# Will this change to a Trainium2 kernel pass its check?

The kernel runs 4 model parts in a row (aimv2, gmlpb, mamba370, rnnt) on the 8 cores of one Trainium2 chip. It is written with Tile and Bass and kept as a source tree under src/, which a build step joins into one file. The check builds it, runs it in the instruction-level simulator with the race detector on, and compares the outputs with a reference. The source before the change passes.

## The change

~~~diff
--- a/src/aimv2/dense.py
+++ b/src/aimv2/dense.py
@@ -1,6 +1,7 @@
 from src.aimv2.down import first_out, first_sums
 from src.aimv2.gate_up import gate_up
 from src.aimv2.project import norm, project
+from src.common import vectors
 from src.common.dims import ACT, GELU, LN_EXP, SILU
 from src.common.pe import warm
 from src.common.section import finished, section
@@ -12,7 +13,6 @@
 def dense(k):
     nc = k.nc
     with section(k, "aimv2_dense"):
-        k.act(nc.scalar.activation(k["hf"][:], k["hdt"][:, 1, :], ACT.Exp))
         added, c = project(k)
         k.pe.hold(nc.sync, c)
         rows = constants(k, k.io[0])
@@ -25,6 +25,8 @@
         for _ in range(2):
             copied = turn.copy(nc.scalar, k.act)
         def behind(g):
+            if g == 0:
+                vectors.turn(k, k.bank[6:8])
             if g in ISSUE:
                 k.stream.issue(ISSUE[g])
             if g == 1:
@@ -33,6 +35,7 @@
                 weights.fold(k, g - 2)
         ready = gate_up(k, ready, behind)
         nc.scalar.preload_act_table_set(LN_EXP)
+        k.act(nc.scalar.activation(k["hf"][:], k["hdt"][:, 1, :], ACT.Exp))
         copied[0].hold(nc.tensor, copied[1])
         k.dve.hold(nc.tensor, ready)
         first_sums(k, 0, k.bank[4])
--- a/src/common/exchange.py
+++ b/src/common/exchange.py
@@ -10,6 +10,7 @@
             sizes = {name: int(n) for name, n in (s.split("=") for s in sizes)}
             count = cc.remote_dma_broadcast_einops(out, src, remote_sem=sem, sizes=sizes or None, **{how: pattern})
             cc.wait_inc(sem, count, acquire=[out])
+        return cc.last_trigger
 def to_first(k, *sets):
     with k.tc.collective(replica_groups=CORES, shared_outs=[s[0] for s in sets], sems=len(sets), stream="outputs", alternate_barrier_sems=True) as cc:
         for arm in k.tc.SwitchCoreId([mybir.EngineType.Pool], n=128):
--- a/src/mamba370/weights.py
+++ b/src/mamba370/weights.py
@@ -2,6 +2,7 @@
 from src.common.vectors import column
 def halves(k):
     taps = column(k, "taps", 16)
+    k.dve.hold(k.nc.vector)
     k.dve(k.nc.vector.tensor_scalar(taps, taps, 0.5, None, ALU.mult))
     k.dve(k.nc.vector.tensor_scalar(k["ghalf"][:], column(k, "mamba370_g_a", 8)[:, 4:8], 0.5, None, ALU.mult))
 def fold(k, part):
--- a/src/schedule.py
+++ b/src/schedule.py
@@ -1,9 +1,8 @@
 from src.aimv2 import loads as aimv2_loads
 from src.aimv2.attention import attention
 from src.aimv2.dense import dense
-from src.common import exchange, outputs, vectors
+from src.common import exchange, outputs
 from src.common.dims import AB, ABC
-from src.common.section import section
 from src.gmlpb import loads as gmlpb_loads
 from src.gmlpb.dense_out import dense_out
 from src.gmlpb.spatial import spatial
@@ -27,8 +26,6 @@
     attention(k)
     turn = "R e S t -> S e R t"
     exchange.send(k, (k["recv1a"][:], k["send1a"][:], turn), (k["recv1b"][:], k["send1b"][:], turn))
-    with section(k, "vectors"):
-        vectors.turn(k, k.bank[4:6])
     dense(k)
     exchange.send(k, (k["recv2"][:], k["gvn"][:].rearrange("p (s f) -> p s f", s=8), "R t S f -> S t R f"))
     spatial(k)
@@ -36,8 +33,9 @@
     dense_out(k)
     exchange.send(k, (k["recv4"][:], k["send4"][:], "R p q l -> S p R q l"))
     sequence(k)
-    exchange.send(k, (k["recv5"][:], k["send5"][:], "R p S f l -> S p R f l"))
-    y1, first = outputs.gather(k, ("y1_all", k["y1"][:]), ("y0_first", k["y0_0"][:]))
+    sent = exchange.send(k, (k["recv5"][:], k["send5"][:], "R p S f l -> S p R f l"))
+    with k.tc.issue_after(sent.ins):
+        y1, first = outputs.gather(k, ("y1_all", k["y1"][:]), ("y0_first", k["y0_0"][:]))
     last(k)
     rest, = outputs.gather(k, ("y0_rest", k["y0_1"][:]))
     outputs.store(k, outs[1], y1, ABC)
~~~

## Review

The change moves vectors.turn from bank[4:6] in its own section to bank[6:8] inside gate_up, moves the hf activation later, and adds issue_after around a gather. This look asks what stands in dense.py around the three edited places.

~~~text
$ cat -n src/aimv2/dense.py | sed -n '1,66p'
1	from src.aimv2.down import first_out, first_sums
2	from src.aimv2.gate_up import gate_up
3	from src.aimv2.project import norm, project
4	from src.common.dims import ACT, GELU, LN_EXP, SILU
5	from src.common.pe import warm
6	from src.common.section import finished, section
7	from src.gmlpb import dense_in
8	from src.gmlpb.loads import constants
9	from src.gmlpb.position import Turn
10	from src.mamba370 import weights
11	ISSUE = {1: "down01", 2: "win1", 3: "win0", 5: "wout1"}
12	def dense(k):
13	    nc = k.nc
14	    with section(k, "aimv2_dense"):
15	        k.act(nc.scalar.activation(k["hf"][:], k["hdt"][:, 1, :], ACT.Exp))
16	        added, c = project(k)
17	        k.pe.hold(nc.sync, c)
18	        rows = constants(k, k.io[0])
19	        k.stream.issue("wpg")
20	        k.stream.take(nc.vector)
21	        turn = Turn(k)
22	        turn.tiles(k.bank[4:6])
23	        ready = norm(k, added, c)
24	        nc.scalar.preload_act_table_set(SILU)
25	        for _ in range(2):
26	            copied = turn.copy(nc.scalar, k.act)
27	        def behind(g):
28	            if g in ISSUE:
29	                k.stream.issue(ISSUE[g])
30	            if g == 1:
31	                weights.halves(k)
32	            if 2 <= g <= 4:
33	                weights.fold(k, g - 2)
34	        ready = gate_up(k, ready, behind)
35	        nc.scalar.preload_act_table_set(LN_EXP)
36	        copied[0].hold(nc.tensor, copied[1])
37	        k.dve.hold(nc.tensor, ready)
38	        first_sums(k, 0, k.bank[4])
39	        ready = first_out(k, 0, k.bank[4])
40	        turn.tiles([k.bank[b] for b in (5, 7, 3, 6)])
41	        warm(k, k.bank[0], 4)
42	        ready = dense_in.norm_in(k, ready, [k.bank[4]])
43	        nc.scalar.preload_act_table_set(GELU)
44	        for engine, lane in ((nc.scalar, k.act), (nc.scalar, k.act), (nc.vector, k.dve), (nc.vector, k.dve)):
45	            copied = turn.copy(engine, lane)
46	        k.io[0].hold(nc.tensor, rows)
47	        k.io[0].hold(nc.vector, rows)
48	        done = dense_in.second_half(k, ready, k.bank[0:3])
49	        nc.scalar.preload_act_table_set(LN_EXP)
50	        c = dense_in.norm_second(k, done)
51	        ready = dense_in.rstd_second(k, c)
52	        send = dense_in.scale_second(k, ready)
53	        finished(k, "gvn", (k.dve, send))
54	        nc.scalar.preload_act_table_set(GELU)
55	        banks = [k.bank[b] for b in (3, 6, 7, 5)]
56	        copied[0].hold(nc.tensor, copied[1])
57	        k.act.hold(nc.tensor, done[0])
58	        counts = dense_in.first_half(k, banks)
59	        k.act.hold(nc.tensor, done[2])
60	        turn.tiles(k.bank[0:2])
61	        dense_in.gelu_first(k, counts, banks)
62	        for _ in range(2):
63	            turned = turn.copy(nc.vector, k.dve)
64	        last = warm(k, k.bank[4], 14)
65	        finished(k, ["wposT", "bank0", "bank1"], turned, (k.pe, last))
66	        finished(k, "bank2", (k.act, done[2]), (k.pe, last))
~~~

This look asks which banks and tiles vectors.turn touches.

~~~text
$ cat -n src/common/vectors.py | sed -n '1,44p'
1	import concourse.bass as bass
2	from src.common.arena import CONST
3	from src.common.dims import BF16, F32
4	from src.common.pe import flip, flip_out
5	FIRST = {"gmlpb_g_a0": 0, "gmlpb_b_a0": 4, "mamba370_g_a": 8, "mamba370_g_o": 16, "taps": 32, "rnnt_g_m": 48, "rnnt_b_m": 52, "rnnt_b_mup": 56}
6	ROWS = 72
7	PLAN = {
8	    "rows": (CONST + 3488, [ROWS, 128], BF16),
9	    "cols": (CONST + 3744, [128, ROWS], F32),
10	    "urows": (CONST + 4032, [16, 96], BF16),
11	    "ucols": (CONST + 4224, [96, 16], F32),
12	    "skip": (CONST + 4288, [128, 2], BF16),
13	    "hdt": (CONST + 4320, [128, 2, 4], BF16),
14	    "hf": (CONST + 4352, [128, 4], F32),
15	    "h0": (CONST + 4384, [128, 128], BF16),
16	    "ghalf": (CONST + 4640, [128, 4], F32),
17	}
18	def column(k, name, n):
19	    return k["cols"][:, FIRST[name]:FIRST[name] + n]
20	def load(k, lane):
21	    nc, ins, rows = k.nc, k.ins, k["rows"]
22	    start, pid = nc.gpsimd.dma_start, nc.gpsimd.partition_id()
23	    for name, lo in FIRST.items():
24	        if name != "taps":
25	            src = ins[name].rearrange("(k p) -> k p", p=128)
26	            lane.dma(start(out=rows[lo:lo + src.shape[0], :], in_=src))
27	    taps, lo = ins["mamba370_taps"], FIRST["taps"]
28	    for f in range(2):
29	        lane.dma(start(out=rows[lo + 4 * f:lo + 4 * f + 4, :], in_=taps[:, bass.ds(pid * 256 + 128 * f, 128)]))
30	        lane.dma(start(out=rows[lo + 8 + 4 * f:lo + 12 + 4 * f, :], in_=taps[:, 2048 + 128 * f:2176 + 128 * f]))
31	    lane.dma(start(out=k["urows"][:], in_=ins["gmlpb_b_in0"][0:1536].rearrange("(u p) -> u p", p=96)))
32	    for h in range(4):
33	        out = k["skip"][64 * (h % 2):64 * (h % 2) + 64, h // 2:h // 2 + 1]
34	        lane.dma(start(out=out, in_=ins["mamba370_skip"][h:h + 1].partition_broadcast(64), allow_slow_non_contiguous=True))
35	    for i, n in enumerate(("dt_bias", "a_log")):
36	        lane.dma(start(out=k["hdt"][:, i, :], in_=ins[f"mamba370_{n}"].partition_broadcast(128)))
37	    for g in range(4):
38	        lane.dma(start(out=k["h0"][32 * g:32 * g + 6, :], in_=ins["rnnt_h0"][:, 128 * g:128 * g + 128]))
39	    return lane.n
40	def turn(k, banks):
41	    view, c = flip(k, banks[0], k["rows"], ROWS, 1)
42	    flip_out(k, k["cols"][:].unsqueeze(1), view, c)
43	    view, c = flip(k, banks[1], k["urows"], 16, 1, 96)
44	    flip_out(k, k["ucols"][:].unsqueeze(1), view, c)
~~~

This look asks where gate_up calls behind(g) and which banks its own matmuls use.

~~~text
$ cat -n src/aimv2/gate_up.py | sed -n '1,42p'
1	from src.aimv2.config import HID_GROUPS
2	from src.common.dims import ACT, ALU, OWN
3	from src.common.lanes import Ring
4	def _weight(k, which, f):
5	    if f < 20:
6	        name = f"{('gate', 'up')[which]}{f // 4}"
7	        return name, k[name][:, :, 128 * (f % 4):128 * (f % 4) + 128]
8	    return "gu5", k["gu5"][:, which, :, 128 * (f - 20):128 * (f - 20) + 128]
9	def gate_up(k, ready, behind):
10	    nc, pe, act, dve = k.nc, k.pe, k.act, k.dve
11	    h2T, hid = k["h2T"], k["hid"]
12	    banks = Ring([(k.bank[2 * i], k.bank[2 * i + 1]) for i in range(2)])
13	    dve.hold(nc.tensor, ready)
14	    read, sg_read = {}, {}
15	    for g, (f0, cnt) in enumerate(HID_GROUPS):
16	        pair = banks.take(nc.tensor)
17	        for which in range(2):
18	            for i in range(cnt):
19	                name, w = _weight(k, which, f0 + i)
20	                k.stream.ready(nc.tensor, name)
21	                for kt in range(8):
22	                    last = nc.tensor.matmul(pair[which][:, OWN * i:OWN * i + OWN], w[:, kt, :], h2T[:, kt, :], start=kt == 0, stop=kt == 7)
23	            c = pe(last)
24	            for i in range(cnt):
25	                f = f0 + i
26	                if f % 4 == 3 and f < 20 or f == 21:
27	                    name, _ = _weight(k, which, f)
28	                    if name != "gu5" or which:
29	                        k.stream.release(name, pe, c)
30	            read[which] = c
31	        sg = k[f"sg{g % 2}"]
32	        view = [p[:, 0:OWN * cnt].rearrange("p (i t) -> p i t", t=OWN) for p in pair]
33	        pe.hold(nc.scalar, read[0])
34	        if g >= 2:
35	            dve.hold(nc.scalar, sg_read[g - 2])
36	        c = act(nc.scalar.activation(sg[:, 0:cnt], view[0], ACT.Silu))
37	        act.hold(nc.vector, c)
38	        pe.hold(nc.vector, read[1])
39	        sg_read[g] = dve(nc.vector.tensor_tensor(hid[:, f0:f0 + cnt], sg[:, 0:cnt], view[1], ALU.mult))
40	        banks.give((act, c), (dve, sg_read[g]))
41	        behind(g)
42	    return dve.n
~~~

vectors.turn calls flip and flip_out from src/common/pe.py. This look asks which engines they use and which holds they place on bank and tile.

~~~text
$ cat -n src/common/pe.py | sed -n '1,38p'
1	from src.common.dims import ALU, BF16
2	def flip(k, bank, src, n, tiles, width=128):
3	    step = 1024 // tiles
4	    ps = bank[:].bitcast(BF16).rearrange("p (t n) -> p t n", n=step)
5	    for t in range(tiles):
6	        last = k.nc.tensor.transpose(ps[0:width, t, 0:n], src[:, width * t:width * t + width], k["ident"][0:n, 0:n])
7	    return ps[0:width, :, 0:n], k.pe(last)
8	def flip_out(k, out, view, count, cols=None):
9	    k.pe.hold(k.nc.vector, count)
10	    if cols is None:
11	        return k.dve(k.nc.vector.tensor_copy(out, view))
12	    tiles = view.shape[1]
13	    for t in range(tiles):
14	        last = k.nc.vector.tensor_scalar(out[:, t, :], view[:, t, :], cols[:, t:t + 1], cols[:, tiles + t:tiles + t + 1], ALU.mult, ALU.add)
15	    return k.dve(last)
16	class Feed:
17	    def __init__(self, *pieces):
18	        self.queue = list(pieces)
19	    def add(self, *pieces):
20	        self.queue += pieces
21	    def take(self, n=1):
22	        for i in range(n):
23	            while self.queue:
24	                try:
25	                    next(self.queue[0])
26	                    break
27	                except StopIteration:
28	                    self.queue.pop(0)
29	            else:
30	                return i
31	        return n
32	    def drain(self):
33	        while self.take():
34	            pass
35	def warm(k, bank, n, columns=512):
36	    for _ in range(n):
37	        last = k.nc.tensor.matmul(bank[:, 0:columns], k["ones"][:], k["ones"][:, 0:1].to_broadcast([128, columns]), start=True, stop=True)
38	    return k.pe(last)
~~~

The gate_up lines use Ring, hold and give from src/common/lanes.py. This look asks how a lane counts and what hold waits for when given no count.

~~~text
$ cat -n src/common/lanes.py | sed -n '1,29p'
1	class Lane:
2	    def __init__(self, tc, name):
3	        self.sem, self.n, self.seen = tc.alloc_semaphore(name), 0, {}
4	    def restart(self):
5	        self.n, self.seen = 0, {}
6	    def __call__(self, inst, by=1):
7	        inst.then_inc(self.sem, by)
8	        self.n += by
9	        return self.n
10	    def dma(self, inst):
11	        return self(inst, 16)
12	    def hold(self, engine, count=None):
13	        count = self.n if count is None else count
14	        if count > self.seen.get(engine.engine, 0):
15	            engine.wait_ge(self.sem, count)
16	            self.seen[engine.engine] = count
17	class Ring:
18	    def __init__(self, items):
19	        self.items, self.turn = list(items), -1
20	        self.credit = [None] * len(self.items)
21	    def take(self, *engines):
22	        self.turn += 1
23	        credit = self.credit[self.turn % len(self.items)]
24	        for lane, count in credit or ():
25	            for engine in engines:
26	                lane.hold(engine, count)
27	        return self.items[self.turn % len(self.items)]
28	    def give(self, *credit):
29	        self.credit[self.turn % len(self.items)] = credit
~~~

The turn writes cols and ucols and the moved activation writes hf and reads hdt. This look asks where in src/ these names, rows, urows and vectors are used.

~~~text
$ grep -rnE '"(cols|ucols|rows|urows|hdt|hf|skip|h0|ghalf)"|vectors|column\(' src
src/main.py:6:from src.common.vectors import PLAN as VECTORS
src/aimv2/dense.py:15:        k.act(nc.scalar.activation(k["hf"][:], k["hdt"][:, 1, :], ACT.Exp))
src/aimv2/attention.py:7:from src.common import consts, vectors
src/aimv2/attention.py:73:        k.pool.hold(nc.gpsimd, k.pool(nc.gpsimd.memset(k["h0"][:], 0.0)))
src/aimv2/attention.py:74:        rows = vectors.load(k, vector_lane)
src/aimv2/attention.py:91:        finished(k, list(vectors.PLAN), (vector_lane, rows))
src/schedule.py:4:from src.common import exchange, outputs, vectors
src/schedule.py:30:    with section(k, "vectors"):
src/schedule.py:31:        vectors.turn(k, k.bank[4:6])
src/common/vectors.py:8:    "rows": (CONST + 3488, [ROWS, 128], BF16),
src/common/vectors.py:9:    "cols": (CONST + 3744, [128, ROWS], F32),
src/common/vectors.py:10:    "urows": (CONST + 4032, [16, 96], BF16),
src/common/vectors.py:11:    "ucols": (CONST + 4224, [96, 16], F32),
src/common/vectors.py:12:    "skip": (CONST + 4288, [128, 2], BF16),
src/common/vectors.py:13:    "hdt": (CONST + 4320, [128, 2, 4], BF16),
src/common/vectors.py:14:    "hf": (CONST + 4352, [128, 4], F32),
src/common/vectors.py:15:    "h0": (CONST + 4384, [128, 128], BF16),
src/common/vectors.py:16:    "ghalf": (CONST + 4640, [128, 4], F32),
src/common/vectors.py:18:def column(k, name, n):
src/common/vectors.py:19:    return k["cols"][:, FIRST[name]:FIRST[name] + n]
src/common/vectors.py:21:    nc, ins, rows = k.nc, k.ins, k["rows"]
src/common/vectors.py:31:    lane.dma(start(out=k["urows"][:], in_=ins["gmlpb_b_in0"][0:1536].rearrange("(u p) -> u p", p=96)))
src/common/vectors.py:33:        out = k["skip"][64 * (h % 2):64 * (h % 2) + 64, h // 2:h // 2 + 1]
src/common/vectors.py:36:        lane.dma(start(out=k["hdt"][:, i, :], in_=ins[f"mamba370_{n}"].partition_broadcast(128)))
src/common/vectors.py:38:        lane.dma(start(out=k["h0"][32 * g:32 * g + 6, :], in_=ins["rnnt_h0"][:, 128 * g:128 * g + 128]))
src/common/vectors.py:41:    view, c = flip(k, banks[0], k["rows"], ROWS, 1)
src/common/vectors.py:42:    flip_out(k, k["cols"][:].unsqueeze(1), view, c)
src/common/vectors.py:43:    view, c = flip(k, banks[1], k["urows"], 16, 1, 96)
src/common/vectors.py:44:    flip_out(k, k["ucols"][:].unsqueeze(1), view, c)
src/gmlpb/dense_in.py:4:from src.common.vectors import column
src/gmlpb/dense_in.py:20:    return flip_out(k, k["ghT"][:], view, c, column(k, "gmlpb_g_a0", 8))
src/gmlpb/dense_in.py:75:            last = k.nc.scalar.activation(k["uT"][:, u0 + i, :], banks[g][0:ABC, TILE * i:TILE * i + TILE], ACT.Gelu_apprx_tanh, bias=k["ucols"][:, u0 + i:u0 + i + 1])
src/mamba370/mix.py:53:        c = k.dve(nc.vector.scalar_tensor_tensor(mix[:], k["u"][:, f, :], k["skip"][:, f:f + 1], self.acc[f][:], ALU.mult, ALU.add))
src/mamba370/steps.py:12:    c = dve(nc.vector.tensor_tensor(xb[:], bank[:, 0:16].rearrange("p (r h) -> p r h", r=4), wide(k["hdt"][:, 0, :]), ALU.add))
src/mamba370/steps.py:24:    return dve(nc.vector.scalar_tensor_tensor(da[:], dt[:], -1.0, wide(k["hf"][:]), ALU.mult, ALU.mult))
src/mamba370/own.py:5:from src.common.vectors import column
src/mamba370/own.py:17:    nc, m, g = k.nc, k["recv5"][:].rearrange("p c f l -> p (c f) l"), column(k, "mamba370_g_o", 16)
src/mamba370/weights.py:2:from src.common.vectors import column
src/mamba370/weights.py:4:    taps = column(k, "taps", 16)
src/mamba370/weights.py:6:    k.dve(k.nc.vector.tensor_scalar(k["ghalf"][:], column(k, "mamba370_g_a", 8)[:, 4:8], 0.5, None, ALU.mult))
(48 lines in all)
~~~

project and norm in dense.py precede gate_up, and gate_up rings banks 0 to 3 while flip waits on no earlier reader of its bank. This look asks whether project or norm use banks 6 and 7.

~~~text
$ cat -n src/aimv2/project.py | sed -n '1,56p'
1	from src.common.dims import ABC, ACT, ALU, D
2	from src.common.pe import flip, flip_out
3	from src.common.norms import rstd
4	from src.common.section import finished
5	def project(k):
6	    nc, pe, dve = k.nc, k.pe, k.dve
7	    x0, x1 = k["x1_0"], k["x1_1"]
8	    out = []
9	    for n in range(2):
10	        for h in range(8):
11	            k.stream.ready(nc.tensor, f"wo{h // 4}")
12	            last = nc.tensor.matmul(k.bank[n][0:ABC, :], k["recv1a"][:, h, :], k[f"wo{h // 4}"][:, h % 4, 512 * n:512 * n + 512], start=h == 0, stop=h == 7)
13	        pe.hold(nc.vector, pe(last))
14	        cols = slice(512 * n, 512 * n + 512)
15	        out.append(dve(nc.vector.tensor_tensor(x0[:, cols], k.bank[n][0:ABC, :], k["xo_0"][:, cols], ALU.add)))
16	    for h in range(8):
17	        for n in range(2):
18	            last = nc.tensor.matmul(k.bank[2][D * n:D * n + D, :], k["recv1b"][:, h, :], k[f"wo{h // 4}"][:, h % 4, 512 * n:512 * n + 512], start=h == 0, stop=h == 7)
19	    c = pe(last)
20	    for j in range(2):
21	        k.stream.release(f"wo{j}", pe, c)
22	    return out, c
23	def norm(k, added, c):
24	    nc, pe, act, dve, st = k.nc, k.pe, k.act, k.dve, k["stats2"]
25	    x0, x1, h0, h1 = k["x1_0"], k["x1_1"], k["h2_0"], k["h2_1"]
26	    for n in range(2):
27	        dve.hold(nc.scalar, added[n])
28	        cols = slice(512 * n, 512 * n + 512)
29	        act(nc.scalar.activation(h0[:, cols], x0[:, cols], ACT.Square, scale=1 / 32, accum_out=st[0:ABC, n:n + 1]))
30	    act.hold(nc.vector)
31	    total = dve(nc.vector.tensor_tensor(st[0:ABC, 2:3], st[0:ABC, 0:1], st[0:ABC, 1:2], ALU.add))
32	    ready = rstd(k, st[0:ABC, 3:4], st[0:ABC, 2:3], [(dve, total)])
33	    pe.hold(nc.vector, c)
34	    added1 = dve(nc.vector.tensor_tensor(x1[:], k.bank[2][:], k["xo_1"][:], ALU.add))
35	    act.hold(nc.vector, ready)
36	    scaled = [dve(nc.vector.scalar_tensor_tensor(h0[:, 512 * n:512 * n + 512], x0[:, 512 * n:512 * n + 512], st[0:ABC, 3:4], k["gm_0"][:, 512 * n:512 * n + 512],
37	                                                 ALU.mult, ALU.mult)) for n in range(2)]
38	    dve.hold(nc.scalar, added1)
39	    dve_fold = act(nc.scalar.activation(h1[:], x1[:], ACT.Square, scale=1 / 32, accum_out=st[:, 4:5]))
40	    act.hold(nc.tensor, dve_fold)
41	    c = pe(nc.tensor.matmul(k.bank[3][:, 0:1], k["fold"][:], st[:, 4:5], start=True, stop=True))
42	    ready = rstd(k, st[:, 5:6], k.bank[3][:, 0:1], [(pe, c)])
43	    h2T = k["h2T"]
44	    for n in range(2):
45	        dve.hold(nc.tensor, scaled[n])
46	        view, c = flip(k, k.bank[6 + n], h0[:, 512 * n:512 * n + 512], ABC, 4)
47	        last = flip_out(k, h2T[:, 4 * n:4 * n + 4, 0:ABC], view, c)
48	    act.hold(nc.vector, ready)
49	    c = dve(nc.vector.scalar_tensor_tensor(h1[:], x1[:], st[:, 5:6], k["gm_1"][:], ALU.mult, ALU.mult))
50	    dve.hold(nc.tensor, c)
51	    finished(k, ["xo_0", "xo_1", "gm_0", "gm_1"], (dve, c))
52	    view, c = flip(k, k.bank[0], h1[:], 128, 4)
53	    pe.hold(nc.vector, c)
54	    for n in range(2):
55	        last = nc.vector.tensor_copy(h2T[:, 4 * n:4 * n + 4, ABC:ABC + D], view[:, :, D * n:D * n + D])
56	    return dve(last)
~~~

Bank 6 and 7 copies in norm finish before the dve hold at project.py line 50, which closes their overwrite by the turn. This look asks how exchange.send, to_first and their collectives are written before the change.

~~~text
$ cat -n src/common/exchange.py | sed -n '1,27p'
1	from concourse import mybir
2	from concourse.replica_groups import get_cc_xor_peer_info
3	CORES = [list(range(8))]
4	ENGINES = 3 * 16 + 4 * 8
5	def send(k, *moves):
6	    with k.tc.collective(replica_groups=CORES, shared_outs=[m[0] for m in moves], sems=len(moves)) as cc:
7	        for sem, (out, src, pattern) in zip(cc.sems, moves):
8	            pattern, *sizes = pattern.split(";")
9	            how = "rearrange" if "S" in pattern.split("->")[0] else "repeat"
10	            sizes = {name: int(n) for name, n in (s.split("=") for s in sizes)}
11	            count = cc.remote_dma_broadcast_einops(out, src, remote_sem=sem, sizes=sizes or None, **{how: pattern})
12	            cc.wait_inc(sem, count, acquire=[out])
13	def to_first(k, *sets):
14	    with k.tc.collective(replica_groups=CORES, shared_outs=[s[0] for s in sets], sems=len(sets), stream="outputs", alternate_barrier_sems=True) as cc:
15	        for arm in k.tc.SwitchCoreId([mybir.EngineType.Pool], n=128):
16	            rank = arm.logical % 8
17	            peer = get_cc_xor_peer_info(arm.logical, rank, node_id_4=arm.node_id_4)
18	            if rank == 0:
19	                cc.wait_entry_barrier(synchronizes=[s[0] for s in sets])
20	            for sem, (buffer, parts) in zip(cc.sems, sets):
21	                for place, src in parts:
22	                    if rank:
23	                        cc.remote_dma(place(rank), src, remote_sem=sem, pid=peer.peer_pid, routing_id=peer.peer_routing_id, dma_engine_mask=peer.peer_dma_mask)
24	                    else:
25	                        k.nc.gpsimd.dma_start(out=place(0), in_=src)
26	                if rank == 0:
27	                    cc.wait_inc(sem, len(parts) * ENGINES, acquire=[buffer])
~~~

The new issue_after surrounds outputs.gather in schedule.py. This look asks what gather puts out.

~~~text
$ cat -n src/common/outputs.py | sed -n '1,29p'
1	from src.common import exchange
2	from src.common.dims import A, AB, ABC, BF16, CORES, D, SEQ
3	def on_first(k):
4	    return k.tc.If(k.core == 0)
5	def gather(k, *sources):
6	    out = [k.nc.dram_tensor(name, [CORES, *t.shape], BF16) for name, t in sources]
7	    exchange.to_first(k, *[(g[:], [(lambda rank, g=g: g[rank], t)]) for g, (_, t) in zip(out, sources)])
8	    return out
9	def store(k, out, g, rows):
10	    start = k.nc.sync.dma_start
11	    with on_first(k):
12	        start(out=out[0:480, :].rearrange("(i c j) f -> c i (j f)", c=CORES, j=SEQ), in_=g[:, 0:A, :].rearrange("c (i j) f -> c i (j f)", j=SEQ))
13	        start(out=out[480:512, :].rearrange("(c r) f -> c r f", c=8), in_=g[:, A:AB, :])
14	        if rows == ABC:
15	            start(out=out[512:768, :].rearrange("(c r) f -> c r f", c=8), in_=g[:, AB:ABC, :])
16	def gather_halves(k, y3):
17	    out = [k.nc.dram_tensor(f"y3_{h}", [CORES, 32, 512], BF16) for h in range(2)]
18	    part = lambda g, h, j: (lambda rank: g[rank, :, 128 * j:128 * j + 128], y3[32 * j:32 * j + 32, h, :])
19	    exchange.to_first(k, *[(g[:], [part(g, h, j) for j in range(4)]) for h, g in enumerate(out)])
20	    return out
21	def store_halves(k, out, halves):
22	    with on_first(k):
23	        for h, g in enumerate(halves):
24	            rows = out[240 * h:240 * h + 240, :].rearrange("(i c j) f -> c i (j f)", c=CORES, j=SEQ)
25	            k.nc.sync.dma_start(out=rows, in_=g[:, 0:30, :].rearrange("c (i j) f -> c i (j f)", j=SEQ))
26	def store_last(k, out, g):
27	    with on_first(k):
28	        for n in range(2):
29	            k.nc.sync.dma_start(out=out[768:1280, 512 * n:512 * n + 512].rearrange("(c r) f -> c r f", c=8), in_=g[:, D * n:D * n + D, :])
~~~

The change uses issue_after on k.tc and last_trigger on the collective. This look asks where lib/ defines them.

~~~text
$ grep -rnE 'issue_after|last_trigger' lib/concourse
(library or docs, not printed)
~~~

In the new order halves and fold run on cols that turn wrote shortly before, with a new dve hold in halves. This look asks what fold reads and whether it waits on it.

~~~text
$ cat -n src/mamba370/weights.py | sed -n '1,23p'
1	from src.common.dims import ALU
2	from src.common.vectors import column
3	def halves(k):
4	    taps = column(k, "taps", 16)
5	    k.dve(k.nc.vector.tensor_scalar(taps, taps, 0.5, None, ALU.mult))
6	    k.dve(k.nc.vector.tensor_scalar(k["ghalf"][:], column(k, "mamba370_g_a", 8)[:, 4:8], 0.5, None, ALU.mult))
7	def fold(k, part):
8	    nc, dve, wf, cols = k.nc, k.dve, k["wf"], column(k, "mamba370_g_a", 8)
9	    name, src, n = ("wpg", k["wpg"], 260) if part == 2 else ("wzv", k["wzv"][:, part], 256)
10	    k.stream.ready(nc.vector, name)
11	    lo, g, half = 256 * part, k["ghalf"][:] if part == 0 else cols[:, 4:8], (0.5, ALU.mult) if part == 0 else (None,)
12	    for kt in range(4):
13	        last = nc.vector.tensor_scalar(wf[:, kt, lo:lo + n], src[:, kt, 0:n], cols[:, kt:kt + 1], half[0], ALU.mult, *half[1:])
14	    dve(last)
15	    dve.hold(nc.vector)
16	    for kt in range(4):
17	        last = nc.vector.scalar_tensor_tensor(wf[:, kt, lo:lo + n], src[:, kt + 4, 0:n], g[:, kt:kt + 1], wf[:, kt, lo:lo + n], ALU.mult, ALU.add)
18	    k.stream.release(name, dve, dve(last), last=part > 0)
19	def tap_diagonals(k):
20	    nc = k.nc
21	    for j in range(16):
22	        last = nc.vector.tensor_scalar(k["dtap"][:, j, :], k["ident"][:], column(k, "taps", 16)[:, j:j + 1], None, ALU.mult)
23	    k.dve(last)
~~~

Fold waits on dve before it reads ghalf, and the new hold in halves covers cols. The grep pointed to the issue_after reason at line 1825 of lib/concourse/tile.py. This look asks what edge is added there.

~~~text
$ cat -n lib/concourse/tile.py | sed -n '1770,1849p'
(library or docs, not printed)
~~~

The issue_after lines add issue order on one engine and exempt ready signals. The ACT reads of ucols in dense_in.py follow gate_up, whose line 35 makes ACT wait for the multiplies. Still open is the entry wait of the section. The question is whether any of these stops the kernel.

## Verdict

1. The change moves vectors.turn to banks 6 and 7 behind gate_up group 0, moves the Exp that writes hf, and queues the first gather behind the send5 trigger.
2. Banks: norm fills 6 and 7 (project.py 46) and DVE copies them out. PE waits for a later DVE count at project.py 50. gate_up uses banks 0 to 3. Before the next Turn.tiles, PE waits for the final dve.n (dense.py 37), which covers both turn copies.
3. cols: section order guarded its readers before. Now the added hold in halves waits for the turn copies. fold reads ghalf after its own hold (weights.py 15).
4. ucols: the ACT reader is dense_in.py 75. From group 3 on, ACT waits for sg_read[1] or later (gate_up.py 35), counted after the turn.
5. hf: lane counts are returned values, so the shift is harmless. The LN_EXP table is loaded ahead. rows and hdt carry the loading lane's count from attention.py 91; the entry wait of the section was not shown, so it is weighed as open and likely sound.
6. The weightiest risk is a Pool deadlock: core 0 waits inside the gather for its peers. issue_after adds issue order alone and exempts ready signals (tile.py 1818). Each core triggers send5 before that wait, so no cycle appears.

Forecast: passes.

## The check

~~~text
tile_stack_aimv2_gmlpb_mamba370_rnnt.py: 50 modules, 1949 lines
Relative error of output 0 in the simulator: 3.386e-03
Relative error of output 1 in the simulator: 5.304e-03
Relative error of output 2 in the simulator: 7.124e-03
Relative error of output 3 in the simulator: 8.391e-03
1 passed
~~~

## What the pass rests on

The check printed one pass with the four errors. The safety likely rests on the added dve hold in halves, since the reads of cols follow its writes on one engine. This look asks what docs/ say of ordering within one engine.

~~~text
$ grep -rnE 'same engine|same-engine|RaceCondition|race detector' docs
(library or docs, not printed)
~~~

The same point on one engine matters for the simulator's detector. This look asks whether src/ shows other waits of the vector engine on its own dve lane, as at line 15 of weights.py.

~~~text
$ grep -rnE 'dve\.hold\((k\.)?nc\.vector' src
src/aimv2/scores.py:24:        k.dve.hold(nc.vector)
src/aimv2/scores.py:26:        k.dve.hold(nc.vector)
src/common/norms.py:15:    dve.hold(nc.vector)
src/gmlpb/dense_in.py:41:    dve.hold(nc.vector)
src/gmlpb/dense_in.py:51:    dve.hold(nc.vector)
src/gmlpb/dense_in.py:53:    dve.hold(nc.vector)
src/mamba370/mix.py:18:        k.dve.hold(nc.vector, self.columns)
src/mamba370/link.py:11:    dve.hold(nc.vector)
src/mamba370/steps.py:23:    dve.hold(nc.vector)
src/mamba370/steps.py:35:    dve.hold(nc.vector)
src/mamba370/steps.py:37:    dve.hold(nc.vector)
src/mamba370/steps.py:39:    dve.hold(nc.vector)
src/mamba370/own.py:9:    dve.hold(nc.vector, ready)
src/mamba370/weights.py:5:    k.dve.hold(k.nc.vector)
src/mamba370/weights.py:16:    dve.hold(nc.vector)
src/rnnt/loop.py:49:        dve.hold(nc.vector)
src/rnnt/loop.py:59:        dve.hold(nc.vector)
src/rnnt/loop.py:61:        dve.hold(nc.vector)
src/rnnt/mlp.py:23:    dve.hold(nc.vector)
src/rnnt/mlp.py:25:    dve.hold(nc.vector)
src/rnnt/mlp.py:36:    dve.hold(nc.vector)
src/rnnt/mlp.py:38:    dve.hold(nc.vector)
src/rnnt/mlp.py:40:    dve.hold(nc.vector)
src/rnnt/mlp.py:72:            dve.hold(nc.vector)
src/rnnt/mlp.py:74:            dve.hold(nc.vector)
src/rnnt/mlp.py:96:    dve.hold(nc.vector)
~~~

The docs grep pointed to docs/trainium-docs/engines/02-vector-engine.md lines 325 to 354, where line 325 reports, for trn2 in the default relaxed ordering mode, stale reads between two consecutive DVE ops with no semaphore between them; src/ shows many own-lane waits. This look asks whether those lines state that the detector treats later instructions as ordered.

~~~text
$ cat -n docs/trainium-docs/engines/02-vector-engine.md | sed -n '323,358p'
(library or docs, not printed)
~~~

Those lines did not state that the race detector orders a later Vector read after an earlier Vector write; they describe held instructions and hangs, and line 325 names a semaphore as one of the things that remove the stale reads it measured. The question is whether removing the added hold in halves leaves the reads of cols unordered.

The added k.dve.hold(k.nc.vector) in halves makes Vector wait on its own lane until the copies of the turn have landed in cols and ucols. The old section boundary gave that order. Without it, the in-place tensor_scalar on taps reads and overwrites the part of cols that the tensor_copy of flip_out wrote, while the ACT and PE waits in gate_up group 1 do not depend on that copy.

~~~diff
--- a/src/mamba370/weights.py
+++ b/src/mamba370/weights.py
@@ -2,7 +2,6 @@
 from src.common.vectors import column
 def halves(k):
     taps = column(k, "taps", 16)
-    k.dve.hold(k.nc.vector)
     k.dve(k.nc.vector.tensor_scalar(taps, taps, 0.5, None, ALU.mult))
     k.dve(k.nc.vector.tensor_scalar(k["ghalf"][:], column(k, "mamba370_g_a", 8)[:, 4:8], 0.5, None, ALU.mult))
 def fold(k, part):
~~~

A data race: the race detector should report RaceCondition on Vector between the tensor_copy into cols at pe.py line 11 and the tensor_scalar on taps in weights.py, with no semaphore between them.

~~~text
tile_stack_aimv2_gmlpb_mamba370_rnnt.py: 50 modules, 1948 lines
E   concourse.bass_interp.WorkerRaceCondition: Worker process crashed during simulation: 1 (exit code 1), 2 (exit code 1), 3 (exit code 1), 4 (exit code 1), 5 (exit code 1), 6 (exit code 1), 7 (exit code 1), 8 (exit code 1)
E   Worker 1 raised bass_rust.RaceCondition: Single-core race (core 0)
E   READ(timed_kernel/cols_1417) without proper synchronization with prior op WRITE(timed_kernel/cols_1417) which is DVE instruction #102, but this READ is only synchronized with DVE instructions through #100.
E   Prior Instruction I-1419 : DVE TensorCopy wait:S[pe]>=108 out=[dt.float32@timed_kernel/cols_1417_set:[[72, 128], [1, 72]]] in=[dt.bfloat16@bank6_set:[[1024, 128], [1, 72]]]  update:S[dve]++1 layer=timed_kernel
E   Current Instruction I-1484 : DVE TensorScalarPtr out=[dt.float32@timed_kernel/cols_1417_set+32:[[72, 128], [1, 16]]] in=[dt.float32@timed_kernel/cols_1417_set+32:[[72, 128], [1, 16]], 0.5] op0=AluOpType.mult reverse0=False op1=AluOpType.bypass reverse1=False apply_transpose=False is_tensor_scalar_addr=False is_scalar_tensor_tensor=False is_tensor_tensor_scan=False negate_second_output=False  update:S[dve]++1 layer=timed_kernel
E   Prior WRITE AP: PhysicalAccessPattern(ap=[[72, 128], [1, 72]], offset=0, dtype=dt.float32, dynamic_ap_info=None, memref='timed_kernel/cols_1417', memsetref='timed_kernel/cols_1417_set', shape_register=None, bass_ap=None)
E   Current READ AP: PhysicalAccessPattern(ap=[[72, 128], [1, 16]], offset=32, dtype=dt.float32, dynamic_ap_info=None, memref='timed_kernel/cols_1417', memsetref='timed_kernel/cols_1417_set', shape_register=None, bass_ap=None)
E   Shadow view of prior WRITE:798
E   Shadow view of current READ:858
E   Prior Instruction Traceback:
E     File "test_sim_stack_aimv2_gmlpb_mamba370_rnnt.py", line 1161, in test_tile_stack_aimv2_gmlpb_mamba370_rnnt
E       _rtest()
E     File "test_sim_stack_aimv2_gmlpb_mamba370_rnnt.py", line 867, in test_tile_stack_aimv2_gmlpb_mamba370_rnnt
E       _ret = tile_stack_aimv2_gmlpb_mamba370_rnnt_kernel(tc, ins, outs)
E     File "src/main.py:26, in tile_stack_aimv2_gmlpb_mamba370_rnnt_kernel
E       schedule__run(k)
E     File "src/schedule.py:29, in schedule__run
E       aimv2_dense__dense(k)
E     File "src/aimv2/dense.py:36, in aimv2_dense__dense
E       ready = aimv2_gate_up__gate_up(k, ready, behind)
E     File "src/aimv2/gate_up.py:41, in aimv2_gate_up__gate_up
E       behind(g)
E     File "src/aimv2/dense.py:29, in behind
E       common_vectors__turn(k, k.bank[6:8])
E     File "src/common/vectors.py:42, in common_vectors__turn
E       common_pe__flip_out(k, k["cols"][:].unsqueeze(1), view, c)
E     File "src/common/pe.py:11, in common_pe__flip_out
E       return k.dve(k.nc.vector.tensor_copy(out, view))
E   Current Instruction Traceback:
E     File "test_sim_stack_aimv2_gmlpb_mamba370_rnnt.py", line 1161, in test_tile_stack_aimv2_gmlpb_mamba370_rnnt
E       _rtest()
E     File "test_sim_stack_aimv2_gmlpb_mamba370_rnnt.py", line 867, in test_tile_stack_aimv2_gmlpb_mamba370_rnnt
E       _ret = tile_stack_aimv2_gmlpb_mamba370_rnnt_kernel(tc, ins, outs)
E     File "src/main.py:26, in tile_stack_aimv2_gmlpb_mamba370_rnnt_kernel
E       schedule__run(k)
E     File "src/schedule.py:29, in schedule__run
E       aimv2_dense__dense(k)
E     File "src/aimv2/dense.py:36, in aimv2_dense__dense
E       ready = aimv2_gate_up__gate_up(k, ready, behind)
E     File "src/aimv2/gate_up.py:41, in aimv2_gate_up__gate_up
...
E     File "src/mamba370/weights.py:5, in mamba370_weights__halves
E       k.dve(k.nc.vector.tensor_scalar(taps, taps, 0.5, None, common_dims__ALU.mult))
E   caused by RuntimeError: in instruction I-1484: OpDebugInfo(OpDebugInfoData { op_name: None, tensorizer_id: None, filename: Some("tile_stack_aimv2_gmlpb_mamba370_rnnt.py"), lineno: Some(1085), bass_funcname: Some("mamba370_weights__halves"), kernel_name: Some("test_tile_stack_aimv2_gmlpb_mamba370_rnnt:timed_kernel"), 
E   (The other workers' errors are in this exception's `raised`, and on stderr.)
1 failed
~~~

## Why

In the changed kernel, vectors.turn writes cols inside the aimv2_dense section, behind gate_up group 0, and halves in src/mamba370/weights.py rescales the taps columns of cols in place behind group 1. The added k.dve.hold(k.nc.vector) makes Vector wait, before that rescaling, for semaphore dve to reach a count that includes the turn's copies. The changed kernel passed; with that line alone removed, the check raised RaceCondition: the read of cols was synchronized with DVE instructions through #100, while the write was #102. The runs do not isolate the move to banks 6 and 7, the later Exp into hf, or issue_after around the first gather. The read of cols in halves held with a section boundary or the dve hold between it and the turn's copy, and failed with neither.

Read before the verdict: src/aimv2/dense.py:1-66, src/common/vectors.py:1-44, src/aimv2/gate_up.py:1-42, src/common/pe.py:1-38, src/common/lanes.py:1-29, src/aimv2/project.py:1-56, src/common/exchange.py:1-27, src/common/outputs.py:1-29, src/mamba370/weights.py:1-23, lib/concourse/tile.py:1770-1849.
